# Will this change to a Trainium2 kernel pass its check?

The kernel runs 3 model parts in a row (siglip, confl, internlm) on the 8 cores of one Trainium2 chip. It is written with Tile and Bass and kept as a source tree under src/, which a build step joins into one file. The check builds it, runs it in the instruction-level simulator with the race detector on, and compares the outputs with a reference. The source before the change passes.

## The change

~~~diff
--- a/src/common/attn.py
+++ b/src/common/attn.py
@@ -75,7 +75,8 @@
         (ss, 8): aps(*tensors["qk"]) + banks(e, *SCORES), (tt, 8): aps(P, e.c.ident_b) + banks(e, 2, 3),
         (mx, 8): aps(tensors["small"]) + banks(e, *SCORES), (pp, 8): aps(P, tensors["small"]) + banks(e, *SCORES),
         (ev, 8 - len(by_act)): aps(PT) + banks(e, 2, 3), (ea, len(by_act)): aps(PT) + banks(e, 2, 3),
-        (mo, 4 * len(groups)): aps(tensors["small"], *tensors["send"]) + banks(e, 4, 5, 6, 7),
+        (mo, 4 * len(groups)): aps(*tensors["send"]),
+        (mo, 4 * len(groups) + 1): aps(tensors["small"]) + banks(e, 4, 5, 6, 7),
         **tensors["fill"],
     }
     with e.tc.tile_critical(done=done):
@@ -103,4 +104,6 @@
         empty(7)
         mix(1)
         finish(1)
+        nc.vector.wait_ge(mo, 4 * len(groups))
+        nc.vector.nop().then_inc(mo, 1)
 
--- a/src/common/ffn.py
+++ b/src/common/ffn.py
@@ -36,7 +36,8 @@
         bank = [(0 if i % 2 else 5) + j for j in range(n)]
         done = {
             (pe, n): aps(w, *hid) + banks(e, *bank),
-            (dv, (n + 1) // 2): aps(piece) + banks(e, *bank[0::2]), (ac, n // 2): aps(piece) + banks(e, *bank[1::2]),
+            (dv, (n + 1) // 2): aps(piece), (ac, n // 2): aps(piece),
+            (dv, (n + 1) // 2 + 1): banks(e, *bank[0::2]), (ac, n // 2 + 1): banks(e, *bank[1::2]),
         }
         with e.tc.tile_critical(done=done):
             for j in range(n):
@@ -51,6 +52,9 @@
                     nc.vector.wait_ge(pe, j + 1)
                     nc.vector.tensor_copy(dst, src).then_inc(dv, 1)
                 m += 1
+            for engine, sem, last in ((nc.vector, dv, (n + 1) // 2), (nc.scalar, ac, n // 2)):
+                engine.wait_ge(sem, last)
+                engine.nop().then_inc(sem, 1)
         e.X.claim(f"recv{i}")
         e.X.scatter(recv[i][:], piece[:])
 def total(e, recv, scale, xb, outs, used):
--- a/src/common/norm.py
+++ b/src/common/norm.py
@@ -73,8 +73,8 @@
     mean, var = A.f32(bank[0], W), A.f32(bank[1], W)
     done = {
         (pe, 1): aps(c.ones_b, *used["x"]) + banks(e, bank[0]), (pe, 2): aps(used["sq"], c.ones_b) + banks(e, bank[1], spare),
-        (dv, 1): aps(outs[0]), (dv, 2): aps(outs[1], *used["x"]) + banks(e, bank[0]), (dv, 3): aps(c.rs),
-        (ac, 3): aps(used["sq"], c.eps, c.rs) + banks(e, bank[1]), (ac, 4): aps(c.scrap),
+        (dv, 1): aps(outs[0]), (dv, 2): aps(outs[1]), (dv, 3): aps(c.rs), (dv, 4): aps(*used["x"]) + banks(e, bank[0]),
+        (ac, 3): aps(c.rs), (ac, 4): aps(used["sq"], c.eps, c.scrap) + banks(e, bank[1]),
     }
     with e.tc.tile_critical(done=done):
         for k in range(K):
@@ -94,5 +94,6 @@
         nc.scalar.activation(c.rs[:, 0:W], var, AF.Sqrt, bias=c.eps[:, eps : eps + 1], scale=1.0 / D).then_inc(ac, 1)
         nc.vector.wait_ge(ac, 3)
         nc.vector.reciprocal(c.rs[:, 0:W], c.rs[:, 0:W]).then_inc(dv, 1)
+        nc.vector.nop().then_inc(dv, 1)
         table(e, after).then_inc(ac, 1)
 
--- a/src/common/order.py
+++ b/src/common/order.py
@@ -19,6 +19,9 @@
         return self.n
     def at(self, n=None):
         return (self.sem, self.n if n is None else n)
+    def behind(self, engine):
+        engine.wait_ge(self.sem, self.n)
+        return self(engine.nop())
 def counts(e, *names):
     return [Count(e.sem[n]) for n in names]
 def table(e, func):
--- a/src/common/proj.py
+++ b/src/common/proj.py
@@ -48,10 +48,12 @@
         nc.vector.tensor_tensor(out[:, k0 : k0 + n, :], ps, bias[:, k0 : k0 + n].unsqueeze(2).to_broadcast([128, n, W]), OP.add)
 def back(e, src, K, W, out, bank, used):
     nc, c, A = e.nc, e.c, e.A
-    pe, ac = sems(e, "pe", "ac")
+    pe, dv, ac = sems(e, "pe", "dv", "ac")
     groups = [(k, min(8, K - k)) for k in range(0, K, 8)]
-    cut, n = K * 64, 1 + len(groups)
-    done = {(pe, len(groups)): aps(used["src"], c.ident_b) + banks(e, *bank), (ac, n): aps(used["out"]) + banks(e, *bank)}
+    cut, n = K * 64, len(groups)
+    done = {
+        (pe, len(groups)): aps(used["src"], c.ident_b) + banks(e, *bank), (dv, 1): aps(used["out"]), (ac, n): aps(used["out"]) + banks(e, *bank),
+    }
     with e.tc.tile_critical(done=done):
         for g, (k0, size) in enumerate(groups):
             ps = A.bf(bank[g], size, 128)[0:W]
@@ -61,7 +63,9 @@
             flat, first = ps.rearrange("p k f -> p (k f)"), k0 * 128
             nc.scalar.wait_ge(pe, g + 1)
             if g == 0:
-                nc.scalar.copy(out[0:W, :], flat[:, 0:cut]).then_inc(ac, 1)
+                nc.vector.wait_ge(pe, 1)
+                nc.vector.tensor_copy(out[0:W, :], flat[:, 0:cut]).then_inc(dv, 1)
+                nc.scalar.wait_ge(dv, 1)
             lo = max(first, cut)
             nc.scalar.copy(out[64 : 64 + W, lo - cut : first + size * 128 - cut], flat[:, lo - first :]).then_inc(ac, 1)
 def store(e, out, every, queue="sync"):
--- a/src/confl/last.py
+++ b/src/confl/last.py
@@ -164,11 +164,11 @@
         nc.vector.wait_ge(dv.sem, scaled)
         nc.vector.wait_ge(dv.sem, dv(nc.vector.tensor_tensor(s.cgz[:], s.cgz[:], over(rs, K, N16), OP.mult)))
         dv(nc.vector.tensor_tensor(s.yz[:], s.cgz[:], spread(vec(s, "b_out"), N16), OP.add))
-        done[dv.at()] = aps(s.xz, s.cenz, s.cgz, s.yz, c.rs, s.cols) + banks(e, 3, 4)
+        done[dv.at()] = aps(s.yz)
         done[ac.at()] = aps(s.cenz, s.sqz, c.rs, c.eps) + banks(e, 4)
         piece.empty(dv, ac, (1,))
         done[pe.at()] = aps(s.f2down, *s.hid, s.xmz, s.sqz, c.ident_b, c.ones_b) + banks(e, 0, 1, 2, 3, 4)
-        done[dv.at()] = piece.used()
+        done[dv.at()] = piece.used() + aps(s.xz, s.cenz, s.cgz, c.rs, s.cols) + banks(e, 3, 4)
         done[ac.at()] = piece.used()
     e.X.gather(s.zall[:], s.yz[:].rearrange("p m t -> p (m t)"), hold=True)
     piece.scatter()
--- a/src/internlm/attn.py
+++ b/src/internlm/attn.py
@@ -69,11 +69,11 @@
         nc.scalar.wait_ge(pe.sem, pe(part(64, B)))
         done[pe.at()] = aps(s.pb, s.vb, s.pdiag, s.PT, *s.V, c.ident_b) + banks(e, 0, 3)
         ac(nc.scalar.copy(s.mixT[:], ps.rearrange("p g b -> p (g b)")))
-        done[ac.at()] = aps(s.mixT) + banks(e, 0)
+        done[ac.at()] = aps(s.mixT)
         other.variance()
         other.out(0)
         other.out(1)
         for count, used in other.used().items():
-            done[count.at()] = used
+            done[count.at()] = used + (banks(e, 0) if count is ac else [])
     e.X.gather(s.mall[:], s.mixT[:])
 
--- a/src/schedule.py
+++ b/src/schedule.py
@@ -63,12 +63,13 @@
     cf_proj.window(e)
     cache.turn_keys(e, range(0, 2))
     sg_ffn.turned(e)
+    keep_warm(e, 5, 6)
     arrived(hold=True)
     sg_ffn.send(e)
     cf_proj.project(e)
     e.stream.after(e.cf.mixr)
+    cache.load_keys(e, range(4, 8))
     cf_load.weights_ffn2(e)
-    cache.load_keys(e, range(4, 8))
     sg_ffn.store(e)
     cf_qkv.release(e)
     conv.gate(e)
@@ -96,9 +97,10 @@
     il_qkv.qkv(e)
     il_attn.scores(e, lambda: last.sums(e))
     il_attn.mix(e, last.Norm)
-    il_out.rows(e)
+    keep_warm(e, 6, 6)
     cf_out.turned(e)
     cf_out.send(e)
+    il_out.rows(e)
     il_out.store_rows(e)
     cf_out.store(e)
     il_out.output(e)
--- a/src/siglip/qkv.py
+++ b/src/siglip/qkv.py
@@ -22,35 +22,37 @@
             if k // 2 % 2:
                 nc.scalar.wait_ge(pe.sem, pairs[k // 2])
                 emptied[k] = (ac.sem, ac(nc.scalar.activation(s.hT[:, k, :], src, AF.Identity, bias=b, scale=g)))
-                listed(ac, s.hT[:], *banks(e, k // 2))
+                listed(ac, *banks(e, k // 2))
             else:
                 nc.vector.wait_ge(pe.sem, pairs[k // 2])
                 emptied[k] = (dv.sem, dv(nc.vector.tensor_scalar(s.hT[:, k, :], src, g, b, op0=OP.mult, op1=OP.add)))
-                listed(dv, s.hT[:], *banks(e, k // 2))
-        listed(dv, s.ga[:])
-        listed(ac, *aps(s.ga, s.xn))
+                listed(dv, *banks(e, k // 2))
+        listed(dv, *aps(s.ga, s.hT))
+        listed(ac, *aps(s.ga, s.xn, s.hT), *banks(e, 5))
         nc.vector.wait_ge(pe.sem, rows)
         nc.vector.wait_ge(dv.sem, dv(nc.vector.tensor_copy(s.cols[:, 0:72], A.bf(7, 72))))
         cols = dv(nc.vector.tensor_scalar(s.cols[:, 68:70], s.cols[:, 68:70], SCALE, None, op0=OP.mult))
+        listed(dv, *aps(s.cols), *banks(e, 6))
         def part(bank, j, h, k):
             return nc.tensor.matmul(A.f32(bank, 512)[0:DH], lhsT=s.wqkv[:, j, k, h * DH : (h + 1) * DH], rhs=s.hT[:, k, :], start=k == ORDER[0], stop=k == ORDER[-1])
         for k in ORDER:
             nc.tensor.wait_ge(*emptied[k])
             q0, k0 = part(5, 0, 0, k), part(6, 1, 0, k)
         q0, k0 = pe(q0), pe(k0)
+        listed(pe, *aps(s.wqkv, s.hT, s.xn, s.rows, c.ident_b, c.ones_b), *banks(e, 0, 1, 2, 3, 4, 5, 6))
         nc.tensor.wait_ge(dv.sem, cols)
         for k in ORDER:
             q1 = part(7, 0, 1, k)
         q1 = pe(q1)
-        listed(pe, *aps(s.wqkv, s.hT, s.xn, s.rows, c.ident_b, c.ones_b), *banks(e, 0, 1, 2, 3, 4, 5, 6, 7))
+        listed(pe, *banks(e, 7))
         nc.vector.wait_ge(pe.sem, k0)
         dv(nc.vector.tensor_scalar(s.k0[0:DH, :], A.f32(6, 512)[0:DH], s.cols[0:DH, 70:71], None, op0=OP.add))
-        listed(dv, *aps(s.cols, s.k0), *banks(e, 6, 7))
+        listed(dv, s.k0[:])
         nc.scalar.wait_ge(dv.sem, cols)
         for i, (bank, at) in enumerate(((5, q0), (7, q1))):
             nc.scalar.wait_ge(pe.sem, at)
             out = (s.q0, s.q1)[i]
             ac(nc.scalar.activation(out[0:DH, :], A.f32(bank, 512)[0:DH], AF.Identity, bias=s.cols[0:DH, 68 + i : 69 + i], scale=SCALE))
-            listed(ac, *aps(out), *banks(e, bank))
-        listed(ac, s.cols[:])
+            listed(ac, out[:])
+        listed(ac, *banks(e, 7))
 
~~~

## Review

The diff moves tile releases among semaphore counts in src/siglip/qkv.py, where bank 5 and s.hT are now listed at earlier or other counts. Do the counters at each listed call come after the last access of each tile and bank?

~~~text
$ cat -n src/siglip/qkv.py | sed -n '1,62p'
1	from concourse import mybir
2	from src.common.order import aps, banks, counts
3	from src.siglip.config import DH, K, SCALE
4	from src.siglip.norm_in import norm_in
5	OP, AF = mybir.AluOpType, mybir.ActivationFunctionType
6	ORDER = (0, 2, 1, 3, 4, 6, 5, 7, 8)
7	def head(e):
8	    nc, s, A, c = e.nc, e.sg, e.A, e.c
9	    dv, ac, po, pe = counts(e, "dv", "ac", "po", "pe")
10	    done = {}
11	    def listed(count, *tensors):
12	        done.setdefault(count.at(), []).extend(tensors)
13	    with e.tc.tile_critical(done=done):
14	        pairs = norm_in(e, dv, ac, po, pe)
15	        listed(po, *aps(c.mhalf, s.small))
16	        listed(ac, *aps(s.xin0, s.xin2, s.small))
17	        listed(dv, *aps(*s.xin, s.xn, s.small, s.ga16))
18	        rows = pe(nc.tensor.transpose(A.bf(7, 72), s.rows[0:72, :], c.ident_b[0:72, 0:72]))
19	        emptied = {}
20	        for k in ORDER:
21	            src, g, b = A.bf(k // 2, 2, 512)[:, k % 2, :], s.ga[:, 0, k : k + 1], s.ga[:, 1, k : k + 1]
22	            if k // 2 % 2:
23	                nc.scalar.wait_ge(pe.sem, pairs[k // 2])
24	                emptied[k] = (ac.sem, ac(nc.scalar.activation(s.hT[:, k, :], src, AF.Identity, bias=b, scale=g)))
25	                listed(ac, s.hT[:], *banks(e, k // 2))
26	            else:
27	                nc.vector.wait_ge(pe.sem, pairs[k // 2])
28	                emptied[k] = (dv.sem, dv(nc.vector.tensor_scalar(s.hT[:, k, :], src, g, b, op0=OP.mult, op1=OP.add)))
29	                listed(dv, s.hT[:], *banks(e, k // 2))
30	        listed(dv, s.ga[:])
31	        listed(ac, *aps(s.ga, s.xn))
32	        nc.vector.wait_ge(pe.sem, rows)
33	        nc.vector.wait_ge(dv.sem, dv(nc.vector.tensor_copy(s.cols[:, 0:72], A.bf(7, 72))))
34	        cols = dv(nc.vector.tensor_scalar(s.cols[:, 68:70], s.cols[:, 68:70], SCALE, None, op0=OP.mult))
35	        def part(bank, j, h, k):
36	            return nc.tensor.matmul(A.f32(bank, 512)[0:DH], lhsT=s.wqkv[:, j, k, h * DH : (h + 1) * DH], rhs=s.hT[:, k, :], start=k == ORDER[0], stop=k == ORDER[-1])
37	        for k in ORDER:
38	            nc.tensor.wait_ge(*emptied[k])
39	            q0, k0 = part(5, 0, 0, k), part(6, 1, 0, k)
40	        q0, k0 = pe(q0), pe(k0)
41	        nc.tensor.wait_ge(dv.sem, cols)
42	        for k in ORDER:
43	            q1 = part(7, 0, 1, k)
44	        q1 = pe(q1)
45	        listed(pe, *aps(s.wqkv, s.hT, s.xn, s.rows, c.ident_b, c.ones_b), *banks(e, 0, 1, 2, 3, 4, 5, 6, 7))
46	        nc.vector.wait_ge(pe.sem, k0)
47	        dv(nc.vector.tensor_scalar(s.k0[0:DH, :], A.f32(6, 512)[0:DH], s.cols[0:DH, 70:71], None, op0=OP.add))
48	        listed(dv, *aps(s.cols, s.k0), *banks(e, 6, 7))
49	        nc.scalar.wait_ge(dv.sem, cols)
50	        for i, (bank, at) in enumerate(((5, q0), (7, q1))):
51	            nc.scalar.wait_ge(pe.sem, at)
52	            out = (s.q0, s.q1)[i]
53	            ac(nc.scalar.activation(out[0:DH, :], A.f32(bank, 512)[0:DH], AF.Identity, bias=s.cols[0:DH, 68 + i : 69 + i], scale=SCALE))
54	            listed(ac, *aps(out), *banks(e, bank))
55	        listed(ac, s.cols[:])
~~~

The diff moves il_out.rows and a cache.load_keys call in src/schedule.py and adds two keep_warm calls. What order of calls surrounds the cache.load_keys call?

~~~text
$ cat -n src/schedule.py | sed -n '1,80p'
1	from src.common import consts
2	from src.common.order import keep_warm
3	from src.confl import attn as cf_attn, conv, ffn as cf_ffn, last, load as cf_load, out as cf_out, proj as cf_proj, qkv as cf_qkv
4	from src.internlm import attn as il_attn, cache, load as il_load, out as il_out, qkv as il_qkv
5	from src.siglip import attn as sg_attn, ffn as sg_ffn, load as sg_load, proj as sg_proj, qkv as sg_qkv
6	def siglip(e):
7	    sg_load.first(e)
8	    e.pid_dve = e.nc.vector.partition_id()
9	    keep_warm(e, 5, 12)
10	    sg_qkv.head(e)
11	    e.pid_pool = e.nc.gpsimd.partition_id()
12	    sg_load.weights(e)
13	    cf_load.weights_ffn1(e)
14	    cf_load.rows(e)
15	    il_load.rows(e)
16	    consts.edges(e)
17	    sg_attn.attention(e)
18	    sg_proj.residual_in(e)
19	    sg_ffn.prepare(e)
20	    keep_warm(e, 6, 18)
21	    e.stream.after(e.sg.mixr)
22	    cache.load_keys(e, range(8, 16))
23	    sg_proj.project(e)
24	    cf_load.vectors(e)
25	    il_load.vectors(e)
26	    cf_load.rotary(e)
27	    cf_ffn.prepare(e, "f1", e.cf.f1up, 6)
28	    e.stream.after(e.sg.hall1)
29	    cf_load.weights_qkv(e)
30	    cache.load_values(e, range(0, 2))
31	    cf_load.diagonals(e, range(0, 1))
32	    keep_warm(e, 7, 6)
33	    sg_ffn.up(e)
34	    cf_load.diagonals(e, range(1, 2))
35	    sg_ffn.down(e)
36	    cf_qkv.prepare(e)
37	    keep_warm(e, 6, 5)
38	    e.stream.after(e.sg.recv2)
39	    cache.load_keys(e, range(0, 4))
40	    sg_ffn.total(e)
41	def confl(e):
42	    cf_ffn.norm_first(e)
43	    cf_load.diagonals(e, range(2, 5))
44	    cache.turn_keys(e, range(8, 13), by_act=True)
45	    keep_warm(e, 5, 4)
46	    e.stream.after(e.cf.hall1)
47	    cf_load.weights_out(e)
48	    il_load.angles(e)
49	    cf_ffn.first(e)
50	    cf_load.diagonals(e, range(5, 8))
51	    keep_warm(e, 6, 8)
52	    cf_ffn.total(e)
53	    cf_qkv.normed(e)
54	    cf_qkv.halo(e)
55	    cache.turn_keys(e, range(13, 16))
56	    keep_warm(e, 5, 4)
57	    e.stream.after(e.cf.hall1)
58	    cf_load.weights_pw1(e, 0)
59	    cf_load.weights_pw1(e, 1)
60	    cf_load.weights_pw2(e)
61	    cf_qkv.qkv(e)
62	    arrived = cf_attn.attention(e)
63	    cf_proj.window(e)
64	    cache.turn_keys(e, range(0, 2))
65	    sg_ffn.turned(e)
66	    arrived(hold=True)
67	    sg_ffn.send(e)
68	    cf_proj.project(e)
69	    e.stream.after(e.cf.mixr)
70	    cf_load.weights_ffn2(e)
71	    cache.load_keys(e, range(4, 8))
72	    sg_ffn.store(e)
73	    cf_qkv.release(e)
74	    conv.gate(e)
75	    il_load.weights_qkv(e)
76	    cache.load_values(e, range(2, 3))
77	    cf_ffn.prepare(e, "f2", e.cf.f2up, 0)
78	    conv.taps(e)
79	    conv.finish(e)
80	    cf_ffn.norm_second(e)
~~~

Lines 46 to 55 of src/siglip/qkv.py show the last reads of banks 5 and 6 and of s.cols coming after the counts at which the changed listing releases them. Going on from the imports at line 2: what do aps, banks, Count and keep_warm do?

~~~text
$ cat -n src/common/order.py | sed -n '1,75p'
1	from concourse import mybir
2	AF = mybir.ActivationFunctionType
3	SEMS = {
4	    "pe": "PE", "ss": "PE scores", "tt": "PE turned", "pv": "PE mixes", "fp": "PE fill",
5	    "dv": "DVE", "mx": "DVE maxima", "ev": "DVE evacuations", "mo": "DVE mixes",
6	    "ac": "ACT", "pp": "ACT exponentials", "ea": "ACT evacuations", "fe": "ACT fill",
7	    "po": "Pool",
8	}
9	def allocate(tc):
10	    return {n: tc.alloc_semaphore(n) for n in SEMS}
11	def sems(e, *names):
12	    return [e.sem[n] for n in names]
13	class Count:
14	    def __init__(self, sem):
15	        self.sem, self.n = sem, 0
16	    def __call__(self, op):
17	        op.then_inc(self.sem, 1)
18	        self.n += 1
19	        return self.n
20	    def at(self, n=None):
21	        return (self.sem, self.n if n is None else n)
22	def counts(e, *names):
23	    return [Count(e.sem[n]) for n in names]
24	def table(e, func):
25	    return e.nc.scalar.activation(e.c.scrap[:, 1:2], e.c.scrap[:, 0:1], func)
26	def busy(e, bank, n):
27	    ones = e.c.ones_b
28	    for _ in range(n):
29	        op = e.nc.tensor.matmul(e.A.f32(bank, 512), lhsT=ones[:], rhs=ones[:, 0:1].to_broadcast([128, 512]), start=True, stop=True)
30	    return op
31	def keep_warm(e, bank, n):
32	    pe = e.sem["pe"]
33	    with e.tc.tile_critical(done={(pe, 1): [e.c.ones_b[:], *banks(e, bank)]}):
34	        busy(e, bank, n).then_inc(pe, 1)
35	def aps(*tensors):
36	    return [t[:] for t in tensors]
37	def banks(e, *numbers):
38	    return [e.A.bank[b][:] for b in numbers]
~~~

Line 17 of src/schedule.py puts sg_attn.attention after head, and the diff changes src/common/attn.py. Which banks does the attention touch, on which engine, and could a wait inside it cover the late reads of head?

~~~text
$ cat -n src/common/attn.py | sed -n '1,80p'
1	from concourse import mybir
2	from src.common.order import aps, banks, sems
3	OP, AF, AX = mybir.AluOpType, mybir.ActivationFunctionType, mybir.AxisListType
4	SCORES = (0, 1, 7)
5	AHEAD = len(SCORES)
6	def attention(e, q, k, v, P, PT, nm, den, send, dh, pad, windows, fill, tensors, by_act):
7	    nc, A = e.nc, e.A
8	    ss, tt, mx, pp, ev, ea, pv, mo = sems(e, "ss", "tt", "mx", "pp", "ev", "ea", "pv", "mo")
9	    fl = fill.sem
10	    width, slots = windows[0][4], P.shape[1]
11	    groups = sorted({w[0] for w in windows})
12	    per = len(windows) // len(groups)
13	    def on_act(i):
14	        return sum(t in by_act for t in range(i + 1))
15	    def emptied(i):
16	        nc.tensor.wait_ge(ev, i + 1 - on_act(i))
17	        if on_act(i):
18	            nc.tensor.wait_ge(ea, on_act(i))
19	    def scores(i):
20	        return A.f32(SCORES[i % AHEAD], 512)
21	    def score(i):
22	        h, t = divmod(i, 4)
23	        if i >= AHEAD:
24	            nc.tensor.wait_ge(pp, i - AHEAD + 1)
25	        nc.tensor.matmul(scores(i), lhsT=q[h][:, t * 128 : (t + 1) * 128], rhs=k[h], start=True, stop=True).then_inc(ss, 1)
26	    def maximum(i):
27	        nc.vector.wait_ge(ss, i + 1)
28	        nc.vector.tensor_reduce(nm[:, i : i + 1], scores(i), axis=AX.X, op=OP.max, negate=True).then_inc(mx, 1)
29	    def exponent(i):
30	        nc.scalar.wait_ge(mx, i + 1)
31	        if i >= slots:
32	            nc.scalar.wait_ge(tt, i - slots + 1)
33	        nc.scalar.activation(P[:, i % slots, :], scores(i), AF.Exp, bias=nm[:, i : i + 1]).then_inc(pp, 1)
34	    def turn(i):
35	        nc.tensor.wait_ge(pp, i + 1)
36	        if i >= 2:
37	            emptied(i - 2)
38	        pt = A.bf(2 + i % 2, 4, 128)
39	        for kt in range(4):
40	            op = nc.tensor.transpose(pt[:, kt, :], P[:, i % slots, kt * 128 : (kt + 1) * 128], e.c.ident_b[:])
41	        op.then_inc(tt, 1)
42	    def empty(i):
43	        h, t = divmod(i, 4)
44	        dst, src = PT[:, h, :, pad + t * 128 : pad + (t + 1) * 128], A.bf(2 + i % 2, 4, 128)
45	        if i in by_act:
46	            nc.scalar.wait_ge(tt, i + 1)
47	            nc.scalar.copy(dst, src).then_inc(ea, 1)
48	        else:
49	            nc.vector.wait_ge(tt, i + 1)
50	            nc.vector.tensor_copy(dst, src).then_inc(ev, 1)
51	    def mix(h):
52	        nc.tensor.wait_ge(fl, fill.v_ready)
53	        for n, (bank, part, parts, first, w) in enumerate(windows):
54	            emptied(4 * h + min(3, (first + w - 1 - pad) // 128))
55	            ps = A.f32(bank + len(groups) * h, parts, dh + 1)[0:w, part, :]
56	            for kt in range(4):
57	                op = nc.tensor.matmul(ps, lhsT=PT[:, h, kt, first : first + w], rhs=v[:, kt, h, :], start=kt == 0, stop=kt == 3)
58	            if (n + 1) % per == 0:
59	                op.then_inc(pv, 1)
60	    def finish(h):
61	        for n, bank in enumerate(groups):
62	            g = len(groups) * h + n
63	            parts = windows[n * per][2]
64	            ps, d = A.f32(bank + len(groups) * h, parts, dh + 1)[0:width], den[0:width, g * per : (g + 1) * per]
65	            nc.vector.wait_ge(pv, g + 1)
66	            nc.vector.reciprocal(d, ps[:, :, dh]).then_inc(mo, 1)
67	            nc.vector.wait_ge(mo, 2 * g + 1)
68	            rows = send(h, n)
69	            for j, (lo, hi, out) in enumerate(rows):
70	                part = d[lo:hi].unsqueeze(2).to_broadcast([hi - lo, per, dh])
71	                op = nc.vector.tensor_tensor(out, ps[lo:hi, :, 0:dh], part, OP.mult)
72	            op.then_inc(mo, 1)
73	    done = {
74	        (pv, 2 * len(groups)): aps(PT, v) + banks(e, 4, 5, 6, 7),
75	        (ss, 8): aps(*tensors["qk"]) + banks(e, *SCORES), (tt, 8): aps(P, e.c.ident_b) + banks(e, 2, 3),
76	        (mx, 8): aps(tensors["small"]) + banks(e, *SCORES), (pp, 8): aps(P, tensors["small"]) + banks(e, *SCORES),
77	        (ev, 8 - len(by_act)): aps(PT) + banks(e, 2, 3), (ea, len(by_act)): aps(PT) + banks(e, 2, 3),
78	        (mo, 4 * len(groups)): aps(tensors["small"], *tensors["send"]) + banks(e, 4, 5, 6, 7),
79	        **tensors["fill"],
80	    }
~~~

The diff lists s.cols at the count named cols, while lines 47 and 53 of src/siglip/qkv.py read it later. Which lines of src/siglip touch or place cols, k0, q0 and q1, and which call the attention?

~~~text
$ grep -rnE 'cols|\bk0\b|\bq0\b|\bq1\b|attention|free|recv|mixr|keep' src/siglip
src/siglip/proj.py:6:    proj.turn(e.nc, e.c, e.A, e.sg.xo[:], K, W, e.sg.cols[:, 18:27], e.sg.xb, 5)
src/siglip/proj.py:9:    recv = s.mixr[:].rearrange("p r f -> p (r f)")
src/siglip/proj.py:10:    used = {"src": [s.mixr, s.mixT], "x": [s.xb], "cols": [s.cols], "out": [s.x1], "copy": [s.xm]}
src/siglip/proj.py:11:    proj.project(e, K, W, s.wo, s.xb, s.x1, s.xm, [0, 1, 2, 3, 4], used, recv=recv, bias=s.cols[:, 54:63], src=s.mixT)
src/siglip/proj.py:14:    nc.gpsimd.tensor_tensor(s.xb[:], s.x1[:], norm.spread(s.cols[:, 45:54], W), OP.add)
src/siglip/attn.py:15:            nc.scalar.activation(s.k1[0:DH, :], A.f32(4, 512)[0:DH], AF.Identity, bias=s.cols[0:DH, 71:72]).then_inc(self.sem, 1)
src/siglip/attn.py:37:def attention(e):
src/siglip/attn.py:40:    q, k = [s.q0[:], s.q1[:]], [s.k0[:], s.k1[:]]
src/siglip/attn.py:47:        "qk": [s.q0, s.q1, s.k0, s.k1], "small": s.top, "send": [s.mixs],
src/siglip/attn.py:48:        "fill": {(fill.pe, 3): aps(s.wqkv, s.hT) + banks(e, 4, 5, 6), (fill.sem, 5): aps(s.k1, s.v, s.cols) + banks(e, 4, 5, 6)},
src/siglip/attn.py:50:    attn.attention(e, q, k, s.v, s.P, s.PT, s.top[:, 0:8], s.top[:, 8:16], send, DH, 0, windows, fill, tensors, (3, 7))
src/siglip/attn.py:51:    e.X.scatter(s.mixr[:], s.mixs[:])
src/siglip/plan.py:5:    "cols": (CONST + 1824, [128, 72], F32),
src/siglip/plan.py:14:    **{n: (ACT + 27648 + 1024 * i, [128, 512], BF) for i, n in enumerate(("q0", "q1", "k0", "k1"))},
src/siglip/plan.py:21:    "mixr": (ACT + 46816, [64, 8, 144], BF),
src/siglip/plan.py:37:    **{f"recv{i}": (ACT + 36864 + 3072 * i, [128, 8, 192], BF) for i in range(3)},
src/siglip/plan.py:42:ARRIVALS = ("mixr", "hall0", "hall1", "rall", "recv0", "recv1", "recv2", "yall")
src/siglip/ffn.py:8:    e.nc.vector.tensor_copy(s.b16[:], s.cols[:, 36:45])
src/siglip/ffn.py:9:    up = s.cols[:, 63:68]
src/siglip/ffn.py:10:    fold.fold(e, s.wup, K, [(0, FF, up, 1.0, up)], s.cols[:, 27:36], s.b16, 5, {"b16": s.b16, "cols": [s.cols]})
src/siglip/ffn.py:13:    f.up(e, s.hall, s.rall, K, s.wup, FF, s.cols[:, 63:68], AF.Gelu_apprx_tanh, s.hid, [s.cols])
src/siglip/ffn.py:16:    f.down(e, s.hid, FF, s.wdown, s.send, s.recv)
src/siglip/ffn.py:19:    f.total(e, s.recv, 1.0, s.xb, [s.yT], [s.xb])
src/siglip/ffn.py:20:    e.X.grant_pieces(s.recv)
src/siglip/load.py:13:    for t in (s.q0, s.q1, s.k0, s.k1):
src/siglip/qkv.py:33:        nc.vector.wait_ge(dv.sem, dv(nc.vector.tensor_copy(s.cols[:, 0:72], A.bf(7, 72))))
src/siglip/qkv.py:34:        cols = dv(nc.vector.tensor_scalar(s.cols[:, 68:70], s.cols[:, 68:70], SCALE, None, op0=OP.mult))
src/siglip/qkv.py:39:            q0, k0 = part(5, 0, 0, k), part(6, 1, 0, k)
src/siglip/qkv.py:40:        q0, k0 = pe(q0), pe(k0)
src/siglip/qkv.py:41:        nc.tensor.wait_ge(dv.sem, cols)
src/siglip/qkv.py:43:            q1 = part(7, 0, 1, k)
src/siglip/qkv.py:44:        q1 = pe(q1)
src/siglip/qkv.py:46:        nc.vector.wait_ge(pe.sem, k0)
src/siglip/qkv.py:47:        dv(nc.vector.tensor_scalar(s.k0[0:DH, :], A.f32(6, 512)[0:DH], s.cols[0:DH, 70:71], None, op0=OP.add))
src/siglip/qkv.py:48:        listed(dv, *aps(s.cols, s.k0), *banks(e, 6, 7))
src/siglip/qkv.py:49:        nc.scalar.wait_ge(dv.sem, cols)
src/siglip/qkv.py:50:        for i, (bank, at) in enumerate(((5, q0), (7, q1))):
src/siglip/qkv.py:52:            out = (s.q0, s.q1)[i]
src/siglip/qkv.py:53:            ac(nc.scalar.activation(out[0:DH, :], A.f32(bank, 512)[0:DH], AF.Identity, bias=s.cols[0:DH, 68 + i : 69 + i], scale=SCALE))
src/siglip/qkv.py:55:        listed(ac, s.cols[:])
~~~

The attention in src/common/attn.py takes s.q0, s.q1, s.k0, s.k1 and banks 4 to 6 in one critical section, which could cover the late reads of head. From the grep in src/siglip: what does src/siglip/attn.py run on banks 4, 5 and 6?

~~~text
$ cat -n src/siglip/attn.py | sed -n '1,52p'
1	from concourse import mybir
2	from src.common import attn
3	from src.common.order import aps, banks, sems
4	from src.siglip.config import DH, K
5	AF = mybir.ActivationFunctionType
6	class Fill:
7	    v_ready = 5
8	    def __init__(self, e):
9	        self.e = e
10	        self.pe, self.sem = sems(e, "fp", "fe")
11	    def __call__(self, i):
12	        nc, s, A = self.e.nc, self.e.sg, self.e.A
13	        def k1():
14	            nc.scalar.wait_ge(self.pe, 1)
15	            nc.scalar.activation(s.k1[0:DH, :], A.f32(4, 512)[0:DH], AF.Identity, bias=s.cols[0:DH, 71:72]).then_inc(self.sem, 1)
16	        def values():
17	            nc.scalar.wait_ge(self.pe, i + 1)
18	            nc.scalar.copy(s.v[:, 2 * (i - 1) : 2 * i, :, 0:DH], A.f32(4 + i, 2, 2, DH)).then_inc(self.sem, 2)
19	        if i == 0:
20	            ps = A.f32(4, 512)[0:DH]
21	            for k in range(K):
22	                op = nc.tensor.matmul(ps, lhsT=s.wqkv[:, 1, k, DH:], rhs=s.hT[:, k, :], start=k == 0, stop=k == K - 1)
23	            op.then_inc(self.pe, 1)
24	            return k1
25	        if i in (1, 2):
26	            ps = A.f32(4 + i, 2, 2, DH)
27	            for j in range(2):
28	                t = 2 * (i - 1) + j
29	                for k in range(K):
30	                    op = nc.tensor.matmul(
31	                        ps[:, j, :, :].rearrange("p h e -> p (h e)"), lhsT=s.hT[:, k, t * 128 : (t + 1) * 128], rhs=s.wqkv[:, 2, k, :], start=k == 0, stop=k == K - 1
32	                    )
33	            op.then_inc(self.pe, 1)
34	            if i == 1:
35	                nc.tensor.wait_ge(self.sem, 1)
36	            return values
37	def attention(e):
38	    nc, s = e.nc, e.sg
39	    nc.gpsimd.memset(s.v[:, :, :, DH : DH + 1], 1.0)
40	    q, k = [s.q0[:], s.q1[:]], [s.k0[:], s.k1[:]]
41	    fill = Fill(e)
42	    def send(h, n):
43	        out = s.mixs[:].rearrange("p (t a) f -> p t a f", a=2)
44	        return [(64 * a, 64 * a + 64, out[:, :, a, h * DH : (h + 1) * DH]) for a in range(2)]
45	    windows = [(6, t, 4, 128 * t, 128) for t in range(4)]
46	    tensors = {
47	        "qk": [s.q0, s.q1, s.k0, s.k1], "small": s.top, "send": [s.mixs],
48	        "fill": {(fill.pe, 3): aps(s.wqkv, s.hT) + banks(e, 4, 5, 6), (fill.sem, 5): aps(s.k1, s.v, s.cols) + banks(e, 4, 5, 6)},
49	    }
50	    attn.attention(e, q, k, s.v, s.P, s.PT, s.top[:, 0:8], s.top[:, 8:16], send, DH, 0, windows, fill, tensors, (3, 7))
51	    e.X.scatter(s.mixr[:], s.mixs[:])
~~~

The early listings matter or not depending on what a critical section waits for at its start. Which lines of the docs treat tile_critical and its done argument?

~~~text
$ grep -rnE 'tile_critical|critical.*done|done.*critical' docs
(library or docs, not printed)
~~~

The diff changes back in src/common/proj.py, where the first copy moves to the vector engine and the scalar engine waits on dv. What do the counts of ac and dv look like in that file?

~~~text
$ cat -n src/common/proj.py | sed -n '1,75p'
1	from concourse import mybir
2	from src.common.order import aps, banks, sems, table
3	OP, AF = mybir.AluOpType, mybir.ActivationFunctionType
4	def project(e, K, W, w, xb, out, copy, bank, used, recv=None, bias=None, src=None):
5	    nc, c, A = e.nc, e.c, e.A
6	    pe, dv, ac = sems(e, "pe", "dv", "ac")
7	    cut = K // 2
8	    groups = [(m, min(4, K - m)) for m in range(0, K, 4)]
9	    n0 = 2 if recv is not None else 0
10	    n, nd = n0 + len(groups), n0 + 2 * len(groups)
11	    done = {
12	        (pe, n): aps(w, *used["src"], *([c.ident_b] if n0 else [])) + banks(e, *bank),
13	        (dv, nd - 1): aps(*used["copy"]), (dv, nd): aps(*(used["src"][1:] if n0 else []), *used["x"], *used["cols"], *used["out"]) + banks(e, *bank),
14	        (ac, 1): aps(c.scrap),
15	    }
16	    with e.tc.tile_critical(done=done):
17	        table(e, AF.Sqrt).then_inc(ac, 1)
18	        if recv is not None:
19	            for i, (a, b) in enumerate(((0, cut), (cut, K))):
20	                ps = A.bf(bank[i], b - a, W)
21	                for k in range(a, b):
22	                    op = nc.tensor.transpose(ps[:, k - a, :], recv[:, k * 128 : (k + 1) * 128], c.ident_b[0:W, 0:W])
23	                op.then_inc(pe, 1)
24	                nc.vector.wait_ge(pe, i + 1)
25	                nc.vector.tensor_tensor(src[:, a:b, :], ps, bias[:, a:b].unsqueeze(2).to_broadcast([128, b - a, W]), OP.add).then_inc(dv, 1)
26	        for half, (a, b) in enumerate(((0, cut), (cut, K))):
27	            if n0:
28	                nc.tensor.wait_ge(dv, half + 1)
29	            for g, (m0, size) in enumerate(groups):
30	                ps = A.f32(bank[n0 + g], size, W)
31	                for j in range(size):
32	                    for k in range(a, b):
33	                        op = nc.tensor.matmul(
34	                            ps[:, j, :], lhsT=w[:, k, (m0 + j) * 128 : (m0 + j + 1) * 128], rhs=src[:, k, :],
35	                            start=j + k == 0, stop=k == K - 1, skip_group_check=True,
36	                        )
37	                if half:
38	                    op.then_inc(pe, 1)
39	                    nc.vector.wait_ge(pe, n0 + g + 1)
40	                    for o in (copy, out):
41	                        nc.vector.tensor_tensor(o[:, m0 : m0 + size, :], ps, xb[:, m0 : m0 + size, :], OP.add).then_inc(dv, 1)
42	def turn(nc, c, A, src, K, W, bias, out, bank):
43	    for k0 in range(0, K, 8):
44	        n = min(8, K - k0)
45	        ps = A.bf(bank + k0 // 8, n, W)
46	        for k in range(n):
47	            nc.tensor.transpose(ps[:, k, :], src[:, (k0 + k) * 128 : (k0 + k + 1) * 128], c.ident_b[0:W, 0:W])
48	        nc.vector.tensor_tensor(out[:, k0 : k0 + n, :], ps, bias[:, k0 : k0 + n].unsqueeze(2).to_broadcast([128, n, W]), OP.add)
49	def back(e, src, K, W, out, bank, used):
50	    nc, c, A = e.nc, e.c, e.A
51	    pe, ac = sems(e, "pe", "ac")
52	    groups = [(k, min(8, K - k)) for k in range(0, K, 8)]
53	    cut, n = K * 64, 1 + len(groups)
54	    done = {(pe, len(groups)): aps(used["src"], c.ident_b) + banks(e, *bank), (ac, n): aps(used["out"]) + banks(e, *bank)}
55	    with e.tc.tile_critical(done=done):
56	        for g, (k0, size) in enumerate(groups):
57	            ps = A.bf(bank[g], size, 128)[0:W]
58	            for k in range(size):
59	                op = nc.tensor.transpose(ps[:, k, :], src[:, k0 + k, :], c.ident_b[:])
60	            op.then_inc(pe, 1)
61	            flat, first = ps.rearrange("p k f -> p (k f)"), k0 * 128
62	            nc.scalar.wait_ge(pe, g + 1)
63	            if g == 0:
64	                nc.scalar.copy(out[0:W, :], flat[:, 0:cut]).then_inc(ac, 1)
65	            lo = max(first, cut)
66	            nc.scalar.copy(out[64 : 64 + W, lo - cut : first + size * 128 - cut], flat[:, lo - first :]).then_inc(ac, 1)
67	def store(e, out, every, queue="sync"):
68	    F = every.shape[2]
69	    def body():
70	        for c in range(2):
71	            getattr(e.nc, queue).dma_start(out=out[:, c * F : (c + 1) * F].rearrange("(r p) f -> p r f", p=64), in_=every[64 * c : 64 * c + 64, :, :])
72	    e.X.on_first(queue, body)
~~~

The lines of src/siglip/attn.py put k1 and the values on banks 4, 5 and 6. In back, the diff puts a scalar wait for dv 1 behind the new vector copy, ahead of the scalar copy of line 66 of src/common/proj.py. From the diff's bare nop in src/common/norm.py: which increments and waits surround it?

~~~text
$ cat -n src/common/norm.py | sed -n '40,99p'
40	            nc.vector.scalar_tensor_tensor(cen[:, a:b, :], over(mean, b - a, W), -1.0 / D, x[:, a:b, :], op0=OP.mult, op1=OP.add).then_inc(dv, 1)
41	            nc.scalar.wait_ge(dv, i + 1)
42	            nc.scalar.activation(sq[:, a:b, :], cen[:, a:b, :], AF.Square).then_inc(ac, 1)
43	            nc.tensor.wait_ge(ac, i + 1)
44	            for k in range(a, b):
45	                op = nc.tensor.matmul(var, lhsT=c.ones_b[:], rhs=sq[:, k, :], start=k == 0, stop=k == K - 1)
46	        op.then_inc(pe, 1)
47	        if spare is not None:
48	            busy(e, spare, 8).then_inc(pe, 1)
49	        nc.scalar.wait_ge(pe, 2)
50	        nc.scalar.activation(rs, var, AF.Sqrt, bias=c.eps[:, eps : eps + 1], scale=1.0 / D).then_inc(ac, 1)
51	        nc.vector.wait_ge(ac, 3)
52	        nc.vector.reciprocal(rs, rs).then_inc(dv, 1)
53	        n, m = 3, 3
54	        for i, (a, b) in enumerate(half):
55	            nc.vector.wait_ge(dv, 3)
56	            nc.vector.tensor_tensor(cb[:, a:b, :], cen[:, a:b, :], over(rs, b - a, W), OP.mult).then_inc(dv, 1)
57	            n += 1
58	            nc.vector.wait_ge(dv, n)
59	            if not dve_only:
60	                nc.scalar.wait_ge(dv, n)
61	            for k in range(a, b):
62	                o, g, bb = outs[i][:, k - a, :], gain[:, k : k + 1], bias[:, k : k + 1]
63	                if k - a < on_dve[i]:
64	                    nc.vector.tensor_scalar(o, cb[:, k, :], g, bb, op0=OP.mult, op1=OP.add).then_inc(dv, 1)
65	                else:
66	                    nc.scalar.activation(o, cb[:, k, :], AF.Identity, bias=bb, scale=g).then_inc(ac, 1)
67	            n += on_dve[i]
68	        table(e, after).then_inc(ac, 1)
69	def center(e, x, xm, K, W, eps, outs, sq, bank, used, after, spare):
70	    nc, c, A = e.nc, e.c, e.A
71	    pe, dv, ac = sems(e, "pe", "dv", "ac")
72	    D, cut = K * 128, K // 2
73	    mean, var = A.f32(bank[0], W), A.f32(bank[1], W)
74	    done = {
75	        (pe, 1): aps(c.ones_b, *used["x"]) + banks(e, bank[0]), (pe, 2): aps(used["sq"], c.ones_b) + banks(e, bank[1], spare),
76	        (dv, 1): aps(outs[0]), (dv, 2): aps(outs[1], *used["x"]) + banks(e, bank[0]), (dv, 3): aps(c.rs),
77	        (ac, 3): aps(used["sq"], c.eps, c.rs) + banks(e, bank[1]), (ac, 4): aps(c.scrap),
78	    }
79	    with e.tc.tile_critical(done=done):
80	        for k in range(K):
81	            op = nc.tensor.matmul(mean, lhsT=c.ones_b[:], rhs=xm[:, k, :], start=k == 0, stop=k == K - 1)
82	        op.then_inc(pe, 1)
83	        busy(e, spare, 2)
84	        nc.vector.wait_ge(pe, 1)
85	        for i, (a, b) in enumerate(((0, cut), (cut, K))):
86	            nc.vector.scalar_tensor_tensor(outs[i][:], over(mean, b - a, W), -1.0 / D, x[:, a:b, :], op0=OP.mult, op1=OP.add).then_inc(dv, 1)
87	            nc.scalar.wait_ge(dv, i + 1)
88	            nc.scalar.activation(sq[:, a:b, :], outs[i][:], AF.Square).then_inc(ac, 1)
89	            nc.tensor.wait_ge(ac, i + 1)
90	            for k in range(a, b):
91	                op = nc.tensor.matmul(var, lhsT=c.ones_b[:], rhs=sq[:, k, :], start=k == 0, stop=k == K - 1)
92	        op.then_inc(pe, 1)
93	        nc.scalar.wait_ge(pe, 2)
94	        nc.scalar.activation(c.rs[:, 0:W], var, AF.Sqrt, bias=c.eps[:, eps : eps + 1], scale=1.0 / D).then_inc(ac, 1)
95	        nc.vector.wait_ge(ac, 3)
96	        nc.vector.reciprocal(c.rs[:, 0:W], c.rs[:, 0:W]).then_inc(dv, 1)
97	        table(e, after).then_inc(ac, 1)
~~~

The nops that the diff adds in src/common/attn.py and src/common/ffn.py follow a wait, while the one in src/common/norm.py does not. Which lines of the docs say whether a nop's increment can pass the completion of an earlier instruction of its engine?

~~~text
$ grep -rnE '\bnop\b|nop\(' docs
(library or docs, not printed)
~~~

The docs grep pointed to docs/trainium-docs/programming-models/02-tile.md lines 118 to 140 on critical sections and done. What does a count in done release, and for which later instructions does Tile wait on it?

~~~text
$ cat -n docs/trainium-docs/programming-models/02-tile.md | sed -n '116,175p'
(library or docs, not printed)
~~~

The docs grep showed, in memories/02-psum.md lines 212 and 214, that a nop is handled by the sequencer, so its increment can precede completion of dispatched work; 02-tile.md showed that, with done=, Tile holds a later instruction that depends on how the section used a listed tile until the value listed for that tile is reached, and that a tile listed under several keys counts as finished when all of them are reached. Who calls center, and which lines then use c.rs, listed at dv 3?

~~~text
$ grep -rnE 'c\.rs\b|\brs = |center\(|norm\.[a-z_]+\(' src
src/internlm/attn.py:68:        other.center()
src/internlm/qkv.py:19:    new, rs = s.small[:, 8:10], s.small[:, 0:1]
src/common/norm.py:13:    cen, cb, sq, rs = t.cen[:, 0:K, 0:W], t.cb[:, 0:K, 0:W], t.sq[:, 0:K, 0:W], c.rs[:, 0:W]
src/common/norm.py:22:        (dv, 4 + on_dve[0]): aps(*used["out"][0]), (dv, nd): aps(t.cen, t.cb, c.rs, *used["out"][1], *used["cols"]),
src/common/norm.py:26:    done[(ac, 3)] += aps(t.cen, c.rs)
src/common/norm.py:69:def center(e, x, xm, K, W, eps, outs, sq, bank, used, after, spare):
src/common/norm.py:76:        (dv, 1): aps(outs[0]), (dv, 2): aps(outs[1], *used["x"]) + banks(e, bank[0]), (dv, 3): aps(c.rs),
src/common/norm.py:77:        (ac, 3): aps(used["sq"], c.eps, c.rs) + banks(e, bank[1]), (ac, 4): aps(c.scrap),
src/common/norm.py:94:        nc.scalar.activation(c.rs[:, 0:W], var, AF.Sqrt, bias=c.eps[:, eps : eps + 1], scale=1.0 / D).then_inc(ac, 1)
src/common/norm.py:96:        nc.vector.reciprocal(c.rs[:, 0:W], c.rs[:, 0:W]).then_inc(dv, 1)
src/confl/proj.py:10:    nc.gpsimd.tensor_tensor(s.xw[:, :, PAD : PAD + W], s.xf[:], norm.spread(bo, W), OP.add)
src/confl/proj.py:13:    nc.gpsimd.tensor_tensor(s.xw[:, :, 0:PAD], left, norm.spread(bo, PAD), OP.add)
src/confl/proj.py:14:    nc.gpsimd.tensor_tensor(s.xw[:, :, PAD + W : WW], right, norm.spread(bo, PAD), OP.add)
src/confl/last.py:26:    rs = s.rall[:].rearrange("p r t -> p (r t)")[:, N:512]
src/confl/last.py:112:    rs = s.rall[:].rearrange("p r t -> p (r t)")[:, 0:N]
src/confl/last.py:136:    rs = c.rs[:, 0:N16]
src/confl/last.py:167:        done[dv.at()] = aps(s.xz, s.cenz, s.cgz, s.yz, c.rs, s.cols) + banks(e, 3, 4)
src/confl/last.py:168:        done[ac.at()] = aps(s.cenz, s.sqz, c.rs, c.eps) + banks(e, 4)
src/confl/last.py:192:        self.cen, self.cb, self.sq, self.rs = s.cen[:, :, 0:W], s.cb, s.sq[:, :, 0:W], e.c.rs[:, 0:W]
src/confl/last.py:198:    def center(self):
src/confl/last.py:235:            self.dv: aps(s.xb, s.xm, s.xf, s.cen, s.cb, c.rs, s.cols, s.yT) + banks(self.e, 7, *SUMS),
src/confl/last.py:236:            self.ac: aps(s.cen, s.cb, s.sq, c.rs, c.eps, s.cols, s.yT) + banks(self.e, 4),
src/confl/conv.py:13:    norm.ln_columns(e, s.xa, s.xaw, K, WW, vec(s, "g_c"), vec(s, "b_c"), 1, s.hw, Wide(s), [4, 5], used, AF.Sigmoid, spare=6)
src/confl/conv.py:64:    nc.gpsimd.tensor_tensor(s.xb[:], s.xa[:, :, PAD : PAD + W], norm.spread(vec(s, "b_pw2"), W), OP.add)
src/confl/conv.py:66:    norm.ln_columns(e, s.cv, s.xm, K, W, vec(s, "g_dw"), vec(s, "b_dw"), 1, s.hn, s, [4, 5], used, AF.Silu, spare=6, dve_only=True)
src/confl/ffn.py:15:    norm.center(e, x, xm, K, W, 1, s.h, s.sq[:, :, 0:W], [1, 2], {"x": src, "sq": s.sq}, AF.Silu, 5)
src/confl/ffn.py:16:    arrived = e.X.centred(s.hall, s.rall, s.h, e.c.rs[:, 0:W])
src/confl/ffn.py:17:    nc.gpsimd.tensor_scalar(s.xb[:], norm.spread(vec(s, f"b_{n}down"), W), 0.5, None, op0=OP.mult)
src/confl/qkv.py:21:    norm.center(e, s.xf, s.xm, K, W, 1, s.h, s.sq[:, :, 0:W], [1, 2], {"x": [s.xf, s.xm], "sq": s.sq}, AF.Exp, 5)
src/confl/qkv.py:22:    e.X.centred(s.hall, s.rall, s.h, e.c.rs[:, 0:W])()
src/siglip/proj.py:12:    norm.center(e, s.x1, s.xm, K, W, 0, s.h, s.sq, [6, 7], {"x": [s.x1, s.xm], "sq": s.sq}, AF.Gelu_apprx_tanh, 5)
src/siglip/proj.py:13:    e.X.centred(s.hall, s.rall, s.h, e.c.rs[:, 0:W])()
src/siglip/proj.py:14:    nc.gpsimd.tensor_tensor(s.xb[:], s.x1[:], norm.spread(s.cols[:, 45:54], W), OP.add)
~~~

The grep showed center called at src/siglip/proj.py:12, src/confl/ffn.py:15 and src/confl/qkv.py:21, each followed by X.centred with c.rs. So c.rs, listed at dv 3, has a real user outside the section. Does the check report that the added nop can meet this count before the reciprocal has finished?

## Verdict

1. The change releases tiles at other counts and adds nops that raise mo, dv and ac. In center (src/common/norm.py) x and bank[0] move from dv 2 to a new dv 4, raised by a vector nop.
2. Before, dv rose three times: two centred halves, then the reciprocal of line 96. The count 3 listed for c.rs therefore meant a finished reciprocal.
3. Now the nop follows the reciprocal with no wait on dv 3. The docs say that the sequencer handles a nop and that its increment can fire while dispatched work is still running. The wait for ac 3 at line 95 holds both, but does not order them. Either increment can take dv from 2 to 3.
4. Both sides: src/siglip/proj.py:13, src/confl/ffn.py:16 and src/confl/qkv.py:22 hand c.rs to X.centred, and Tile derives that wait from dv 3. It can pass with c.rs unfinished. The nops in attn.py and ffn.py come after waits for the preceding count.
5. In head, bank 5, bank 6 and s.cols are released before the reads at lines 47 and 53. Attention needs q0, q1, k0 and k1, which likely covers the banks; the fill order was not read, so this stays open, as does the next writer of s.cols.
6. In back, the scalar engine waits for dv 1 before its own increment, so the vector read of the bank is covered. The moved calls in schedule.py and the listings in internlm/attn.py and last.py were not followed and stay open.
7. The nop weighs most: semaphore race.

Forecast: semaphore race.

## The check

~~~text
tile_stack_siglip_confl_internlm.py: 37 modules, 1969 lines
E   concourse.bass_interp.WorkerRaceCondition: Worker process crashed during simulation: 1 (exit code 1), 2 (exit code 1), 3 (exit code 1), 4 (exit code 1), 5 (exit code 1), 6 (exit code 1), 7 (exit code 1), 8 (exit code 1)
E   Worker 1 raised bass_rust.SemaphoreRace: Pool (I-1176) waits for semaphore $106 dv >= 56, which can be met by DVE (I-1161) (incremented it to 56) and also by DVE (I-1162) (incremented it to 57): on hardware the wait may pass after either.
E   (The other workers' errors are in this exception's `raised`, and on stderr.)
1 failed
~~~

## Finding the cause

The run answers that a Pool wait for dv at 56 can be met by DVE I-1161 and I-1162, two neighbouring increments. This grep, from those numbers in the message, asks whether check.log names the source lines of the three instructions.

~~~text
$ grep -rnE 'I-11(61|62|76)|SemaphoreRace|norm\.py|proj\.py|ffn\.py' check.log
29:bass_rust.SemaphoreRace: Pool (I-1176) waits for semaphore $106 dv >= 56, which can be met by DVE (I-1161) (incremented it to 56) and also by DVE (I-1162) (incremented it to 57): on hardware the wait may pass after either.
43:bass_rust.SemaphoreRace: Pool (I-1176) waits for semaphore $106 dv >= 56, which can be met by DVE (I-1161) (incremented it to 56) and also by DVE (I-1162) (incremented it to 57): on hardware the wait may pass after either.
57:bass_rust.SemaphoreRace: Pool (I-1176) waits for semaphore $106 dv >= 56, which can be met by DVE (I-1161) (incremented it to 56) and also by DVE (I-1162) (incremented it to 57): on hardware the wait may pass after either.
71:bass_rust.SemaphoreRace: Pool (I-1176) waits for semaphore $106 dv >= 56, which can be met by DVE (I-1161) (incremented it to 56) and also by DVE (I-1162) (incremented it to 57): on hardware the wait may pass after either.
85:bass_rust.SemaphoreRace: Pool (I-1176) waits for semaphore $106 dv >= 56, which can be met by DVE (I-1161) (incremented it to 56) and also by DVE (I-1162) (incremented it to 57): on hardware the wait may pass after either.
99:bass_rust.SemaphoreRace: Pool (I-1176) waits for semaphore $106 dv >= 56, which can be met by DVE (I-1161) (incremented it to 56) and also by DVE (I-1162) (incremented it to 57): on hardware the wait may pass after either.
113:bass_rust.SemaphoreRace: Pool (I-1176) waits for semaphore $106 dv >= 56, which can be met by DVE (I-1161) (incremented it to 56) and also by DVE (I-1162) (incremented it to 57): on hardware the wait may pass after either.
127:bass_rust.SemaphoreRace: Pool (I-1176) waits for semaphore $106 dv >= 56, which can be met by DVE (I-1161) (incremented it to 56) and also by DVE (I-1162) (incremented it to 57): on hardware the wait may pass after either.
142:E   Worker 1 raised bass_rust.SemaphoreRace: Pool (I-1176) waits for semaphore $106 dv >= 56, which can be met by DVE (I-1161) (incremented it to 56) and also by DVE (I-1162) (incremented it to 57): on hardware the wait may pass after either.
~~~

check.log repeats the pair of DVE increments and gives no source lines for them. The pair fits the reciprocal and the unguarded nop of center in src/common/norm.py. Does a wait for dv 3 ahead of that nop clear the semaphore race, and does the rest of the change then pass?

The message names a Pool wait for dv >= 56 that DVE I-1161 (to 56) or I-1162 (to 57) can meet. These are likely the reciprocal at src/common/norm.py:96 and the nop that the change adds in center. The listed count 3 for c.rs becomes 56 if dv stands at 53 at the section's entry, and X.centred takes c.rs at once after center. The nop is handled by the sequencer, so its increment does not wait for the dispatched reciprocal. With dv at 55, the nop can raise it to 56, and the Pool wait then passes while c.rs is unfinished. The change's line nc.vector.nop().then_inc(dv, 1) set this off, because it has no wait for dv 3 ahead of it, unlike the nops added in src/common/attn.py and src/common/ffn.py.

~~~diff
--- a/src/common/norm.py
+++ b/src/common/norm.py
@@ -94,6 +94,7 @@
         nc.scalar.activation(c.rs[:, 0:W], var, AF.Sqrt, bias=c.eps[:, eps : eps + 1], scale=1.0 / D).then_inc(ac, 1)
         nc.vector.wait_ge(ac, 3)
         nc.vector.reciprocal(c.rs[:, 0:W], c.rs[:, 0:W]).then_inc(dv, 1)
+        nc.vector.wait_ge(dv, 3)
         nc.vector.nop().then_inc(dv, 1)
         table(e, after).then_inc(ac, 1)
 
~~~

The semaphore race on dv 56 should disappear, since the nop can raise dv only after the reciprocal has raised it to 3. The kernel likely passes. The early releases in src/siglip/qkv.py and the moved calls in src/schedule.py were not fully followed and could still bring another error.

~~~text
tile_stack_siglip_confl_internlm.py: 37 modules, 1970 lines
Relative error of output 0 in the simulator: 3.684e-03
Relative error of output 1 in the simulator: 5.353e-03
Relative error of output 2 in the simulator: 6.357e-03
1 passed
~~~

## Why

In center (src/common/norm.py) the change adds a vector nop that raises dv to a new count 4, directly behind the reciprocal that raises dv to 3, a count listed for c.rs. With no wait between the two, the check raised SemaphoreRace: a Pool wait for dv >= 56 could be met by DVE I-1161 or I-1162. The message names no source lines, but adding only nc.vector.wait_ge(dv, 3) ahead of that nop made the kernel pass, which ties the failure to this place. That the Pool wait guards c.rs for X.centred is likely, not shown.

In these runs, the dv count of the reciprocal in center held where no further dv increment followed in the section, or where a nop's increment followed behind a wait for that count, and failed where it followed without that wait.

Read before the verdict: src/siglip/qkv.py:1-62, src/schedule.py:1-80, src/common/order.py:1-75, src/common/attn.py:1-80, src/siglip/attn.py:1-52, src/common/proj.py:1-75, src/common/norm.py:40-99, docs/trainium-docs/programming-models/02-tile.md:116-175.
